# Will this change to a Trainium2 kernel pass its check?

The kernel runs 3 model parts in a row (bertb, ebf, cerebras) on the 8 cores of one Trainium2 chip. It is written with Tile and Bass and kept as a source tree under src/, which a build step joins into one file. The check builds it, runs it in the instruction-level simulator with the race detector on, and compares the outputs with a reference. The source before the change passes.

## The change

~~~diff
--- a/src/bertb/attend.py
+++ b/src/bertb/attend.py
@@ -4,7 +4,7 @@
 from src.common import exchange
 from src.common.mm import accumulate
 from src.common.types import ACT, ALU, AX
-CHUNKS = (("a", 0, 256), ("a", 256, 512), ("a", 768, 512), ("b", 256, 480), ("b", 0, 256))
+CHUNKS = (("a", 1024, 256), ("a", 512, 512), ("b", 256, 480), ("a", 0, 512), ("b", 0, 256))
 KEYS = ((0, 512), (512, 512), (1024, 256))
 N_KEY = T // 128
 N_UNIT = sum(-(-q // 128) for _, _, q in CHUNKS)
@@ -85,9 +85,11 @@
     num, rinv = k.arena.bank(mix_bank(c), 64, nq), t["rinv"][:, 0:nq]
     nc.vector.wait_ge(s.act, n.act + 2 * c + 2)
     if head == "a":
+        if q0 == 0:
+            nc.vector.wait_ge(s.pool, n.pool + 1)
         nc.vector.tensor_tensor(t["mixa"][:, q0 : q0 + nq], num, rinv, ALU.mult).then_inc(att["mv"], 1)
         return
-    dve = n.dve + 2 * (c - 3)
+    dve = n.dve + 2 * (c // 2 - 1)
     for half in range(2):
         nc.vector.tensor_scalar(t["kept"][:, half, 0:nq], rinv, t["par"][0:64, 1 - half : 2 - half], None, ALU.mult).then_inc(s.dve, 1)
     for half in range(2):
@@ -122,7 +124,8 @@
     nc.scalar.preload_act_table_set("natural_log_exp_and_others")
     nc.scalar.wait_ge(s.pe, n.pe)
     nc.vector.wait_ge(s.pe, n.pe)
-    nc.vector.memset(k.t["mixa"][:, T:], 0.0)
+    for edge in (slice(SEG0 - 4, SEG0), slice(T, T + 8)):
+        nc.vector.memset(k.t["mixa"][:, edge], 0.0)
     for c in range(3):
         for piece in PIECES[4 * c : 4 * c + 4]:
             run(k, (score, *piece))
@@ -144,7 +147,7 @@
                 inverse(k, n, c - 1)
                 mix(k, n, c - 1)
             for item in ahead(c, i):
-                if item == (score, 3, 0, 0):
+                if item == (score, 2, 0, 0):
                     nc.tensor.wait_ge(s.dve, n.dve)
                 run(k, item)
             if i == 6 and c + 1 < len(CHUNKS):
@@ -156,21 +159,24 @@
     inverse(k, n, c)
     mix(k, n, c)
     return n._replace(act=n.act + 2 * len(CHUNKS), dve=n.dve + 4)
-def send_a(k, n):
+def send_segs(k, n):
     nc, s, t = k.nc, k.s, k.t
+    nc.gpsimd.wait_ge(s.att["mv"], 2)
+    nc.gpsimd.wait_ge(s.pool, n.pool)
+    segs = windows(t["mixa"], SEG0 - 4, 40).rearrange("p (g r) q -> p g r q", g=3)
+    nc.gpsimd.tensor_copy(t["send"][0:64, :, 64:].rearrange("p r (g q) -> p g r q", g=3), segs).then_inc(s.pool, 1)
     nc.gpsimd.wait_ge(s.att["mv"], 3)
-    nc.gpsimd.wait_ge(s.pool, n.pool)
-    send = t["send"][0:64]
-    nc.gpsimd.tensor_copy(send[:, :, 0:64], t["mixa"][:, 0:SEG0].rearrange("p (r q) -> p r q", r=8)).then_inc(s.pool, 1)
-    segs = windows(t["mixa"], SEG0 - 4, 40).rearrange("p (g r) q -> p g r q", g=3)
-    nc.gpsimd.tensor_copy(send[:, :, 64:].rearrange("p r (g q) -> p g r q", g=3), segs).then_inc(s.pool, 1)
-    nc.gpsimd.wait_ge(s.pool, n.pool + 2)
-    scatter(k, slice(0, 64), "mix0a")
-    return n._replace(pool=n.pool + 2)
-def send_b(k):
-    k.nc.gpsimd.wait_ge(k.s.att["mv"], len(CHUNKS))
-    scatter(k, slice(64, 128), "mix0b")
-def scatter(k, rows, sem):
-    t = k.t
-    exchange.scatter(k, t["recv"][rows, :, 0:LOC], t["send"][rows].rearrange("p r q -> p (r q)"), sem, "R p (S f) -> S p R f")
+    nc.gpsimd.wait_ge(s.pool, n.pool + 1)
+    scatter(k, slice(64, LOC), "mix0a")
+    return n._replace(pool=n.pool + 1)
+def send_rest(k, n):
+    nc, s, t = k.nc, k.s, k.t
+    nc.gpsimd.wait_ge(s.att["mv"], 4)
+    nc.gpsimd.tensor_copy(t["send"][0:64, :, 0:64], t["mixa"][:, 0:SEG0].rearrange("p (r q) -> p r q", r=8)).then_inc(s.pool, 1)
+    nc.gpsimd.wait_ge(s.att["mv"], 5)
+    nc.gpsimd.wait_ge(s.pool, n.pool + 1)
+    scatter(k, slice(0, 64), "mix0b")
+    return n._replace(pool=n.pool + 1)
+def scatter(k, cols, sem):
+    exchange.scatter(k, k.t["recv"][:, :, cols], k.t["send"][:, :, cols], sem, "R p S f -> S p R f")
 
--- a/src/bertb/ffn.py
+++ b/src/bertb/ffn.py
@@ -1,7 +1,7 @@
 from src.bertb.config import LOC, WIDE
 from src.bertb.plan import ATT, B_DOWN, B_O
 from src.common import stream
-from src.common.mm import accumulate, pair, warm
+from src.common.mm import accumulate, pair
 from src.common.types import ACT
 from src.common.vec import column
 COLS = (slice(0, 64), slice(64, WIDE))
@@ -31,11 +31,9 @@
     wo = [k.u[f"bertb_wo{h}"] for h in range(2)]
     for w in wo:
         stream.arrived(nc.tensor, s, w)
-    warm(k, 5, 10)
-    nc.tensor.wait_ge(s.rx["mix0a"], 16)
-    nc.tensor.wait_ge(s.rx["mix0b"], 16)
     nc.tensor.wait_ge(s.pool, n.pool)
     for i in ORDER:
+        nc.tensor.wait_ge(s.rx["mix0b" if i == 0 else "mix0a"], 16)
         for r in range(8):
             for b, ps in enumerate(halves(k, i, 2 * i)):
                 w = wo[r % 2].tensor[:, r // 2, 384 * b : 384 * b + 384]
@@ -66,14 +64,16 @@
             accumulate(nc, ps, [(t["ones"][:, 0:m], bias)], stop=False)
             for c in range(3):
                 accumulate(nc, ps[:, 128 * c : 128 * c + 128], [(t["x1T"][:, 3 * b + c, COLS[i]], t["ident"][:])], start=False, stop=False)
-    for h in range(24):
-        w = k.u[f"bertb_down{h // 6}"]
-        if h % 6 == 0:
-            stream.arrived(nc.tensor, s, w)
-        nc.tensor.wait_ge(s.act, n.act + h + 1)
-        for i in ORDER:
+    for i in ORDER:
+        for h in range(24):
+            w = k.u[f"bertb_down{h // 6}"]
+            if i == ORDER[0]:
+                if h % 6 == 0:
+                    stream.arrived(nc.tensor, s, w)
+                nc.tensor.wait_ge(s.act, n.act + h + 1)
             for b, ps in enumerate(halves(k, i, 4 + 2 * i)):
-                op = accumulate(nc, ps, [(t["hidT"][:, h, COLS[i]], w.tensor[:, h % 6, 384 * b : 384 * b + 384])], start=False, stop=h == 23)
+                part = w.tensor[:, h % 6, 384 * b : 384 * b + 384]
+                op = accumulate(nc, ps, [(t["hidT"][:, h, COLS[i]], part)], start=False, stop=h == 23)
             if h == 23 or (h % 6 == 5 and i == ORDER[1]):
                 op.then_inc(s.pe, 1)
     return n._replace(pe=n.pe + 29, act=n.act + 24)
--- a/src/bertb/plan.py
+++ b/src/bertb/plan.py
@@ -57,6 +57,6 @@
         out.append(Unit(f"bertb_up{b}", [128, 6, 768], by_chunks(src, 3), PE_UP + 6 * b + 6))
     for b in range(4):
         src = down[768 * b : 768 * b + 768, :].rearrange("(k p) n -> p k n", p=128)
-        out.append(Unit(f"bertb_down{b}", [128, 6, D], by_chunks(src, 3), PE_DOWN + b + 1 + b // 3))
+        out.append(Unit(f"bertb_down{b}", [128, 6, D], by_chunks(src, 3), PE_DOWN + b + 2))
     return out
 
--- a/src/ebf/plan.py
+++ b/src/ebf/plan.py
@@ -38,7 +38,7 @@
             ("gated", [128, 12, MID], BF16, 22112),
             ("pairT", [128, 12, MID], BF16, 24576),
             ("mT", [128, 12, 128], BF16, 15392),
-            ("ones_f", [128, 128], F32, 27328),
+            ("ones_f", [128, 128], F32, 74592),
             ("prob", [128, 2, D], BF16, 29344),
             ("probT", [128, 2, 6, 128], BF16, 32416),
             ("key_all", [128, 8, 6, OWN], BF16, 35648),
@@ -56,7 +56,7 @@
             ("y1", [OWN, D], BF16, 61184),
             ("hand_all", [128, 8, 6, 32], BF16, 62720),
             ("max_sum", [LOC, 24], F32, 28320),
-            ("sel", [LOC, 128], BF16, 27040),
+            ("sel", [LOC, 128], BF16, 74336),
             ("ha_own", [128, 6, 128], BF16, 68672),
             ("xhat3", [32, D], BF16, 54080),
             ("hand_own", [128, 6, 32], BF16, 58496),
--- a/src/schedule.py
+++ b/src/schedule.py
@@ -26,24 +26,26 @@
         t = consts.tensors(arena) | bertb_plan.tensors(arena) | ebf_plan.tensors(arena) | cer_plan.tensors(arena)
         shapes = {"y0": [1280, 768], "y1": [768, 768], "y1_all": [256, 768], "xpad": [264, 768], "pbpad": [12, ebf_plan.PB]}
         dram = {name: nc.dram_tensor(f"{name}_rows", shape, BF16) for name, shape in shapes.items()}
-        pid = nc.sync.partition_id()
-        units = stream.place(arena, bertb_plan.units(ins) + ebf_plan.units(ins, dram["pbpad"], pid) + cer_plan.units(ins, pid))
-        k = Kernel(nc, sems.alloc(tc), t, units, arena, ins, dram)
+        k = Kernel(nc, sems.alloc(tc), t, {}, arena, ins, dram)
         done = {(k.s.done, 1): [dram["y0"][:]], (k.s.done, 2): [dram["y1"][:]], (k.s.done, 3): [t["y2_all0"][:]]}
-        rest = [x[:] for name, x in t.items() if name != "y2_all0"] + [u.tensor[:] for u in units.values()]
-        done[k.s.done, 4] = rest + [arena.psum[:]] + [dram[x][:] for x in ("y1_all", "xpad", "pbpad")]
+        rest = done[k.s.done, 4] = [x[:] for name, x in t.items() if name != "y2_all0"] + [arena.psum[:]]
+        rest += [dram[x][:] for x in ("y1_all", "xpad", "pbpad")]
         with tc.tile_critical(name="stack", done=done):
+            first_loads(k)
+            pid = nc.sync.partition_id()
+            k.u.update(stream.place(arena, bertb_plan.units(ins) + ebf_plan.units(ins, dram["pbpad"], pid) + cer_plan.units(ins, pid)))
+            rest += [u.tensor[:] for u in k.u.values()]
             n = bertb(k, pid)
             n = ebf(k, n, pid)
             cerebras(k, n, pid)
         store(tc, outs, dram, t)
+def first_loads(k):
+    load.first_sync(k)
+    load.first_act(k)
+    consts.load_id(k.nc, k.s, k.t)
 def bertb(k, pid):
     nc, s, t = k.nc, k.s, k.t
-    n = Counts()
-    consts.load_id(nc, s, t)
-    load.first_act(k)
-    load.first_sync(k)
-    n = consts.emit(nc, s, n, t)
+    n = consts.emit(nc, s, Counts(), t)
     load.first_pool(k)
     load.rows_sync(k)
     load.own_sync(k, pid)
@@ -54,8 +56,8 @@
     n = project.frames(k, n)
     n = project.emit(k, n)
     n = attend.emit(k, n)
-    n = attend.send_a(k, n)
-    attend.send_b(k)
+    n = attend.send_segs(k, n)
+    n = attend.send_rest(k, n)
     n = ffn.pads(k, n)
     load.late_sync(k)
     ebf_load.rows(k, n.pool)
@@ -69,7 +71,7 @@
     before_up = n
     ffn.up(k, n)
     n = ffn.down(k, before_up)
-    n = norms.norm_m1(k, n, bertb_plan.PE_END - 1)
+    n = norms.norm_m1(k, n, bertb_plan.PE_DOWN + 1)
     return taps.select(k, n)
 def ebf(k, n, pid):
     n = norm_in.emit(k, n)
~~~

## Review

The diff changes CHUNKS in src/bertb/attend.py and replaces send_a and send_b there, so the counts of mv, pool and dve in that file decide several waits. Which instructions of attend.py increment or wait on these semaphores, in which engine order, and how do PIECES, mix and ahead depend on the order of CHUNKS?

~~~text
$ cat -n src/bertb/attend.py | sed -n '1,80p'
1	from src.bertb import project
2	from src.bertb.config import LOC, SEG0, T
3	from src.bertb.project import windows
4	from src.common import exchange
5	from src.common.mm import accumulate
6	from src.common.types import ACT, ALU, AX
7	CHUNKS = (("a", 0, 256), ("a", 256, 512), ("a", 768, 512), ("b", 256, 480), ("b", 0, 256))
8	KEYS = ((0, 512), (512, 512), (1024, 256))
9	N_KEY = T // 128
10	N_UNIT = sum(-(-q // 128) for _, _, q in CHUNKS)
11	RING = 4
12	def units(c):
13	    _, q0, nq = CHUNKS[c]
14	    return [(q0 + u, min(128, nq - u)) for u in range(0, nq, 128)]
15	def unit0(c):
16	    return sum(len(units(i)) for i in range(c))
17	def mix_bank(c):
18	    return 7 - c % 2
19	def score(k, c, u, piece):
20	    nc, att = k.nc, k.s.att
21	    head, (q, m) = CHUNKS[c][0], units(c)[u]
22	    key, n = KEYS[piece]
23	    j = 3 * (unit0(c) + u) + piece
24	    ps = k.arena.bank(j % 3, m, n)
25	    pair = (k.t[f"q{head}"][:, q : q + m], k.t[f"k{head}"][:, key : key + n])
26	    accumulate(nc, ps, [pair], after=(att["mx"], j - 2) if j >= 3 else None).then_inc(att["sc"], 1)
27	    nc.vector.wait_ge(att["sc"], j + 1)
28	    nc.vector.tensor_reduce(k.t["pm"][0:m, j % 12 : j % 12 + 1], ps, AX.X, ALU.max).then_inc(att["mx"], 1)
29	def negate(k, c, u):
30	    nc, att = k.nc, k.s.att
31	    m, g = units(c)[u][1], unit0(c) + u
32	    nc.vector.wait_ge(att["mx"], 3 * g + 3)
33	    if g >= 8:
34	        nc.vector.wait_ge(att["rw"], g - 7)
35	    nc.vector.tensor_reduce(k.t["nm"][0:m, g % 8 : g % 8 + 1], k.t["pm"][0:m, 3 * g % 12 : 3 * g % 12 + 3], AX.X, ALU.max, negate=True).then_inc(att["nm"], 1)
36	def turn(k, c, u):
37	    nc, att = k.nc, k.s.att
38	    m, g = units(c)[u][1], unit0(c) + u
39	    nc.tensor.wait_ge(att["nm"], g + 1)
40	    if u == 0 and c >= 2:
41	        nc.tensor.wait_ge(att["mv"], c - 1)
42	    row = k.arena.bank(mix_bank(c), 1, m, 128 * u, row0=64)
43	    nc.tensor.matmul(row, k.t["nm"][0:m, g % 8 : g % 8 + 1], k.t["ident"][0:m, 0:m], start=True, stop=True).then_inc(att["rw"], 1)
44	def row_copy(k, c):
45	    head, q0, nq = CHUNKS[c]
46	    k.nc.scalar.wait_ge(k.s.att["rw"], unit0(c + 1))
47	    k.nc.scalar.copy(k.t[f"q{head}"][64:65, q0 : q0 + nq], k.arena.bank(mix_bank(c), 1, nq, row0=64)).then_inc(k.s.att["rc"], 1)
48	def turned(k, e):
49	    nc, att = k.nc, k.s.att
50	    c, i = e // N_KEY, e % N_KEY
51	    head, q0, nq = CHUNKS[c]
52	    if i == 0:
53	        nc.tensor.wait_ge(att["rc"], c + 1)
54	    keys, queries = k.t[f"k{head}"][:, 128 * i : 128 * i + 128], k.t[f"q{head}"][:, q0 : q0 + nq]
55	    accumulate(nc, k.arena.bank(3 + e % 3, 128, nq), [(keys, queries)], after=(att["ex"], e - 2) if e >= 3 else None).then_inc(att["st"], 1)
56	def exponential(k, c, i):
57	    nc, att = k.nc, k.s.att
58	    nq, e = CHUNKS[c][2], N_KEY * c + i
59	    nc.scalar.wait_ge(att["st"], e + 1)
60	    if e >= RING:
61	        nc.scalar.wait_ge(att["av"], e - RING + 1)
62	    nc.scalar.activation(out=k.t["pt"][:, e % RING, 0:nq], in_=k.arena.bank(3 + e % 3, 128, nq), func=ACT.Exp).then_inc(att["ex"], 1)
63	def product(k, c, i):
64	    nc, att = k.nc, k.s.att
65	    head, _, nq = CHUNKS[c]
66	    e = N_KEY * c + i
67	    values, exps = k.t["vab"][:, i, "ab".index(head), :], k.t["pt"][:, e % RING, 0:nq]
68	    accumulate(
69	        nc, k.arena.bank(mix_bank(c), 128, nq), [(values, exps)], start=i == 0, stop=i == N_KEY - 1, after=(att["ex"], e + 1)
70	    ).then_inc(att["av"], 1)
71	def log_sum(k, n, c):
72	    nc, s, att, t = k.nc, k.s, k.s.att, k.t
73	    nq = CHUNKS[c][2]
74	    nc.scalar.wait_ge(att["av"], N_KEY * (c + 1))
75	    if c:
76	        nc.scalar.wait_ge(att["mv"], c)
77	    nc.scalar.activation(out=t["rinv"][:, 0:nq], in_=k.arena.bank(mix_bank(c), 64, nq, row0=64), func=ACT.Ln).then_inc(s.act, 1)
78	def inverse(k, n, c):
79	    rinv = k.t["rinv"][:, 0 : CHUNKS[c][2]]
80	    k.nc.scalar.wait_ge(k.s.act, n.act + 2 * c + 1)
~~~

Lines 1-80 showed that units, banks and counts follow the index c, that turn waits on mv for c-1 at line 41, and that log_sum waits on mv at line 76; mix, PIECES and ahead were not shown there. What do the remaining lines of src/bertb/attend.py, which the hunks of the diff edit, show of mix, the score order and the dve counts?

~~~text
$ cat -n src/bertb/attend.py | sed -n '81,160p'
81	    k.nc.scalar.activation(out=rinv, in_=rinv, func=ACT.Exp, scale=-1.0).then_inc(k.s.act, 1)
82	def mix(k, n, c):
83	    nc, s, att, t = k.nc, k.s, k.s.att, k.t
84	    head, q0, nq = CHUNKS[c]
85	    num, rinv = k.arena.bank(mix_bank(c), 64, nq), t["rinv"][:, 0:nq]
86	    nc.vector.wait_ge(s.act, n.act + 2 * c + 2)
87	    if head == "a":
88	        nc.vector.tensor_tensor(t["mixa"][:, q0 : q0 + nq], num, rinv, ALU.mult).then_inc(att["mv"], 1)
89	        return
90	    dve = n.dve + 2 * (c - 3)
91	    for half in range(2):
92	        nc.vector.tensor_scalar(t["kept"][:, half, 0:nq], rinv, t["par"][0:64, 1 - half : 2 - half], None, ALU.mult).then_inc(s.dve, 1)
93	    for half in range(2):
94	        nc.vector.wait_ge(s.dve, dve + 1 + half)
95	        out = t["send"][64:128]
96	        if q0 == 0:
97	            out, by = out[:, :, 32 * half : 32 * half + 32], lambda ap: ap.rearrange("p (r q) -> p r q", r=8)
98	        else:
99	            out = out[:, :, 64:].rearrange("p r (g q) -> p g r q", g=3)[:, :, :, 20 * half : 20 * half + 20]
100	            by = lambda ap: ap.rearrange("p (g r q) -> p g r q", g=3, r=8)
101	        op = nc.vector.tensor_tensor(out, by(num), by(t["kept"][:, half, 0:nq]), ALU.mult)
102	    op.then_inc(att["mv"], 1)
103	PIECES = [(c, u, piece) for c in range(len(CHUNKS)) for u in range(len(units(c))) for piece in range(3)]
104	EARLY = 12
105	def step(j):
106	    return (j - EARLY) * 25 // 30 if j < 42 else 26 + (j - 42) * 3 // 2
107	def ahead(c, i):
108	    out = [(score, *PIECES[j]) for j in range(EARLY, len(PIECES)) if step(j) == N_KEY * c + i]
109	    if i in (5, 6) and c + 1 < len(CHUNKS):
110	        u = len(units(c + 1))
111	        out += [(turn, c + 1, j) for j in range(u) if (j == u - 1) == (i == 6)]
112	    return out
113	def run(k, item):
114	    item[0](k, *item[1:])
115	    if item[0] is score and item[3] == 2:
116	        negate(k, *item[1:3])
117	def emit(k, n):
118	    nc, s = k.nc, k.s
119	    nc.tensor.wait_ge(s.act, n.act)
120	    nc.tensor.wait_ge(s.dve, n.dve)
121	    nc.tensor.wait_ge(s.pool, 12)
122	    nc.scalar.preload_act_table_set("natural_log_exp_and_others")
123	    nc.scalar.wait_ge(s.pe, n.pe)
124	    nc.vector.wait_ge(s.pe, n.pe)
125	    nc.vector.memset(k.t["mixa"][:, T:], 0.0)
126	    for c in range(3):
127	        for piece in PIECES[4 * c : 4 * c + 4]:
128	            run(k, (score, *piece))
129	        project.values(k, n, c)
130	    turn(k, 0, 0)
131	    turn(k, 0, 1)
132	    row_copy(k, 0)
133	    n = project.half_of_b(k, n)
134	    nc.tensor.wait_ge(s.act, n.act + 3)
135	    n = n._replace(pe=n.pe + 3, act=n.act + 3)
136	    for e in range(3):
137	        turned(k, e)
138	    for c in range(len(CHUNKS)):
139	        for i in range(N_KEY):
140	            exponential(k, c, i)
141	            if i == 1 and c:
142	                log_sum(k, n, c - 1)
143	            if i == 3 and c:
144	                inverse(k, n, c - 1)
145	                mix(k, n, c - 1)
146	            for item in ahead(c, i):
147	                if item == (score, 3, 0, 0):
148	                    nc.tensor.wait_ge(s.dve, n.dve)
149	                run(k, item)
150	            if i == 6 and c + 1 < len(CHUNKS):
151	                row_copy(k, c + 1)
152	            product(k, c, i)
153	            if N_KEY * c + i + 3 < N_KEY * len(CHUNKS):
154	                turned(k, N_KEY * c + i + 3)
155	    log_sum(k, n, c)
156	    inverse(k, n, c)
157	    mix(k, n, c)
158	    return n._replace(act=n.act + 2 * len(CHUNKS), dve=n.dve + 4)
159	def send_a(k, n):
160	    nc, s, t = k.nc, k.s, k.t
~~~

Lines 81-160 answered the dve question (line 90 gives offsets 0 and 2 for chunks 3 and 4; the line that the diff puts in its place gives 0 and 2 for chunks 2 and 4) and showed memset and mix writing mixa. Open hazards: earlier writes to mixa and send over a live tile, a zeroed halo, PE counts in down, moved ones_f and sel. Where does src/bertb/plan.py, edited by the diff, place mixa, send, recv and their neighbours, and what are the PE counts?

~~~text
$ cat -n src/bertb/plan.py | sed -n '1,62p'
1	from concourse import bass
2	from src.bertb.config import D, HALF, LOC, T, WIDE
3	from src.common import arena as A
4	from src.common.stream import Unit, by_chunks
5	from src.common.types import BF16, F32
6	PAD = T + 8
7	def tensors(arena):
8	    first = [
9	        ("xs", [128, 10, D], BF16, 0),
10	        ("xT", [128, 6, PAD], BF16, 15360),
11	        ("wkqv", [128, 3, 6, 192], BF16, 30816),
12	        ("ka", [128, T], BF16, 42336),
13	        ("kb", [128, T], BF16, 44896),
14	        ("qa", [128, T], BF16, 47456),
15	        ("qbn", [64, PAD], BF16, 50016),
16	        ("qb", [128, 8 * HALF], BF16, 52608),
17	        ("vab", [128, 10, 2, 128], BF16, 54080),
18	        ("recv", [128, 8, WIDE], BF16, 59200),
19	        ("rows0", [128, 2112], BF16, 62272),
20	        ("own", [120, 2, D], BF16, 67136),
21	        ("gm_bm", [120, 2, D], BF16, 70208),
22	        ("pm", [128, 12], F32, 73280),
23	        ("nm", [128, 16], BF16, 73344),
24	        ("y0a", [128, 384], BF16, 73568),
25	        ("y0b", [120, D], BF16, 75104),
26	    ]
27	    over_xs = [
28	        ("pt", [128, 4, 512], BF16, 0),
29	        ("mixa", [64, PAD], BF16, 4096),
30	        ("send", [128, 8, LOC], BF16, 6688),
31	        ("rinv", [64, 512], F32, 9632),
32	        ("kept", [64, 2, 480], F32, 11680),
33	    ]
34	    ffn = [
35	        ("zhat0", [128, 384], BF16, 15392),
36	        ("zhat1", [120, D], BF16, 16896),
37	        ("x1T", [128, 6, WIDE], BF16, 18432),
38	        ("hidT", [128, 24, WIDE], BF16, 20736),
39	        ("tmp0", [128, 384], F32, 15392),
40	        ("gm_bm0", [128, 2, 384], BF16, 33024),
41	        ("tmp1", [120, D], F32, 29952),
42	    ]
43	    return A.table(arena, A.WORK, A.END, first + over_xs + ffn)
44	PE_PROJECT, PE_ATTEND, PE_VEC, PE_OUT, PE_NORM, PE_UP, PE_DOWN, PE_END = 0, 16, 19, 22, 24, 28, 52, 57
45	ATT = {"sc": 48, "mx": 48, "nm": 16, "rw": 16, "rc": 5, "st": 50, "ex": 50, "av": 50, "mv": 5}
46	B_KQV, B_O, B_DOWN = 0, 576, 1344
47	def units(ins):
48	    wo, up, down = ins["bertb_w_o"], ins["bertb_w_up"], ins["bertb_w_down"]
49	    lo, hi = slice(0, 64), slice(64, 128)
50	    out = []
51	    for h in range(2):
52	        a = bass.AP(wo, 128 * h * D, [[D, 64], [192 * D, 4], [1, D]])
53	        b = bass.AP(wo, 64 * D, [[D, 64], [192 * D, 4], [1, D]])
54	        out.append(Unit(f"bertb_wo{h}", [128, 4, D], [(lo, a), (hi, b)], PE_NORM))
55	    for b in range(4):
56	        src = up[:, 768 * b : 768 * b + 768].rearrange("(k p) n -> p k n", p=128)
57	        out.append(Unit(f"bertb_up{b}", [128, 6, 768], by_chunks(src, 3), PE_UP + 6 * b + 6))
58	    for b in range(4):
59	        src = down[768 * b : 768 * b + 768, :].rearrange("(k p) n -> p k n", p=128)
60	        out.append(Unit(f"bertb_down{b}", [128, 6, D], by_chunks(src, 3), PE_DOWN + b + 1 + b // 3))
61	    return out
~~~

Lines 7-44 answered the placement: mixa 4096, send 6688 and pt overlie xs, y0a begins at 73568 and y0b at 75104, hidT is at 20736, and PE_DOWN is 52 against PE_END 57. Does src/bertb/ffn.py, whose down loop the diff turns round, give ORDER, the banks in halves, the pads of recv and the five increments that PE_DOWN needs?

~~~text
$ cat -n src/bertb/ffn.py | sed -n '1,80p'
1	from src.bertb.config import LOC, WIDE
2	from src.bertb.plan import ATT, B_DOWN, B_O
3	from src.common import stream
4	from src.common.mm import accumulate, pair, warm
5	from src.common.types import ACT
6	from src.common.vec import column
7	COLS = (slice(0, 64), slice(64, WIDE))
8	ORDER = (1, 0)
9	def halves(k, i, bank):
10	    if i:
11	        return [pair(k.arena, bank, 128)[:, b] for b in range(2)]
12	    return [k.arena.bank(bank, 64, 384, row0=64 * b) for b in range(2)]
13	def pads(k, n):
14	    k.nc.gpsimd.memset(k.t["rows1"][:], 0.0).then_inc(k.s.pool, 1)
15	    for name in ("recv", "x1T", "hidT"):
16	        k.nc.gpsimd.memset(k.t[name][:, :, LOC:], 0.0).then_inc(k.s.pool, 1)
17	    return n._replace(pool=n.pool + 4)
18	def residual(k):
19	    nc, s, t = k.nc, k.s, k.t
20	    nc.tensor.wait_ge(s.first["own"], 64)
21	    nc.tensor.wait_ge(s.first["rows0"], 32)
22	    nc.tensor.wait_ge(s.att["mx"], ATT["mx"])
23	    for i in ORDER:
24	        rows, m = ((64, 64), (120, 128))[i]
25	        for b, ps in enumerate(halves(k, i, 2 * i)):
26	            part = slice(384 * b, 384 * b + 384)
27	            accumulate(nc, ps, [(t["ident"][0:rows, 0:m], t["own"][0:rows, i, part])], stop=False)
28	            accumulate(nc, ps, [(t["ones"][:, 0:m], t["rows0"][:, B_O + 384 * b : B_O + 384 * b + 384])], start=False, stop=False)
29	def project(k, n):
30	    nc, s, t = k.nc, k.s, k.t
31	    wo = [k.u[f"bertb_wo{h}"] for h in range(2)]
32	    for w in wo:
33	        stream.arrived(nc.tensor, s, w)
34	    warm(k, 5, 10)
35	    nc.tensor.wait_ge(s.rx["mix0a"], 16)
36	    nc.tensor.wait_ge(s.rx["mix0b"], 16)
37	    nc.tensor.wait_ge(s.pool, n.pool)
38	    for i in ORDER:
39	        for r in range(8):
40	            for b, ps in enumerate(halves(k, i, 2 * i)):
41	                w = wo[r % 2].tensor[:, r // 2, 384 * b : 384 * b + 384]
42	                op = accumulate(nc, ps, [(t["recv"][:, r, COLS[i]], w)], start=False, stop=r == 7)
43	        op.then_inc(s.pe, 1)
44	    return n._replace(pe=n.pe + 2)
45	def up(k, n):
46	    nc, s, t = k.nc, k.s, k.t
47	    nc.tensor.wait_ge(s.dve, n.dve)
48	    nc.tensor.wait_ge(s.act, n.act)
49	    for h in range(24):
50	        w = k.u[f"bertb_up{h // 6}"]
51	        if h % 6 == 0:
52	            stream.arrived(nc.tensor, s, w)
53	        ps, free = k.arena.bank(h % 4, 128, LOC), (s.act, n.act + h - 3) if h >= 4 else None
54	        weights = lambda c: w.tensor[:, c, 128 * (h % 6) : 128 * (h % 6) + 128]
55	        accumulate(nc, ps, [(weights(c), t["x1T"][:, c, 0:LOC]) for c in range(6)], after=free).then_inc(s.pe, 1)
56	        nc.scalar.wait_ge(s.pe, n.pe + h + 1)
57	        bias = t["vec"][:, column("bertb_b_up") + h : column("bertb_b_up") + h + 1]
58	        nc.scalar.activation(out=t["hidT"][:, h, 0:LOC], in_=ps, func=ACT.Gelu_apprx_tanh, bias=bias).then_inc(s.act, 1)
59	    return n._replace(pe=n.pe + 24, act=n.act + 24)
60	def down(k, n):
61	    nc, s, t = k.nc, k.s, k.t
62	    for i in ORDER:
63	        m = (64, 128)[i]
64	        for b, ps in enumerate(halves(k, i, 4 + 2 * i)):
65	            bias = t["rows0"][:, B_DOWN + 384 * b : B_DOWN + 384 * b + 384]
66	            accumulate(nc, ps, [(t["ones"][:, 0:m], bias)], stop=False)
67	            for c in range(3):
68	                accumulate(nc, ps[:, 128 * c : 128 * c + 128], [(t["x1T"][:, 3 * b + c, COLS[i]], t["ident"][:])], start=False, stop=False)
69	    for h in range(24):
70	        w = k.u[f"bertb_down{h // 6}"]
71	        if h % 6 == 0:
72	            stream.arrived(nc.tensor, s, w)
73	        nc.tensor.wait_ge(s.act, n.act + h + 1)
74	        for i in ORDER:
75	            for b, ps in enumerate(halves(k, i, 4 + 2 * i)):
76	                op = accumulate(nc, ps, [(t["hidT"][:, h, COLS[i]], w.tensor[:, h % 6, 384 * b : 384 * b + 384])], start=False, stop=h == 23)
77	            if h == 23 or (h % 6 == 5 and i == ORDER[1]):
78	                op.then_inc(s.pe, 1)
79	    return n._replace(pe=n.pe + 29, act=n.act + 24)
~~~

Lines 60-79 answered the count: the first order now gives one increment, the second gives four at h of 5, 11, 17 and 23, so the five of PE_DOWN to PE_END remain, and COLS[1] is finished at PE_DOWN+1. Which pe values do norm_m1 and its two halves in src/bertb/norms.py wait for, and which tiles do they write while PE still reads hidT?

~~~text
$ cat -n src/bertb/norms.py | sed -n '1,80p'
1	from src.bertb.config import EPS
2	from src.common import norm, transpose
3	from src.common.mm import cols, halves, pair, warm
4	from src.common.types import ALU
5	from src.common.vec import column
6	def stats0(k, n, ps, shift):
7	    nc, s, stat = k.nc, k.s, k.t["stat"]
8	    nc.vector.bn_stats(out=stat[:, 0:6], in_=ps).then_inc(s.dve, 1)
9	    nc.vector.wait_ge(s.dve, n.dve + 1)
10	    nc.vector.tensor_copy(stat[0:64, 6:12], stat[64:128, 0:6]).then_inc(s.dve, 1)
11	    nc.vector.wait_ge(s.dve, n.dve + 2)
12	    two = stat[0:64, 0:12].rearrange("p (a b) -> p a b", a=2)
13	    nc.vector.bn_aggr(out=stat[0:64, norm.MEAN : norm.VAR + 1], in_=two).then_inc(s.dve, 1)
14	    norm.rstd(nc, s, n.dve + 3, n.pool, stat, 64, 0, EPS, k.t["par"])
15	    if shift:
16	        norm.shift_op(nc, s, n.pool + 2, stat, 64, 0)
17	    nc.vector.wait_ge(s.pool, n.pool + 2 + shift)
18	    last = norm.SHIFT if shift else norm.RSTD
19	    nc.vector.tensor_copy(stat[64:128, norm.MEAN : last + 1], stat[0:64, norm.MEAN : last + 1]).then_inc(s.dve, 1)
20	def norm_a(k, n):
21	    nc, s, t = k.nc, k.s, k.t
22	    gain, bias = cols(t["vec"], column("bertb_g_a"), 6), cols(t["vec"], column("bertb_b_a"), 6)
23	    x1, x0 = pair(k.arena, 2, 120), k.arena.bank(0, 128, 384)
24	    nc.vector.wait_ge(s.pe, n.pe - 1)
25	    norm.stats(nc, s, n.dve, n.pool, x1, t["stat"], 120, 16, EPS, t["par"], shift=False)
26	    norm.apply(nc, s, n.dve + 3, n.pool + 2, halves(t["zhat1"][:]), x1, t["stat"], 120, 16)
27	    nc.vector.wait_ge(s.pe, n.pe)
28	    stats0(k, n._replace(dve=n.dve + 4, pool=n.pool + 2), x0, True)
29	    nc.scalar.wait_ge(s.dve, n.dve + 8)
30	    norm.normalize(nc, s, t["zhat0"][:], x0, t["stat"], 128, 0)
31	    warm(k, 1, 5)
32	    nc.tensor.wait_ge(s.dve, n.dve + 4)
33	    transpose.to_psum(nc, s, k.arena, t["zhat1"], t["ident"], 120, (4, 5))
34	    outs = [t["x1T"][:, c, 64:184] for c in range(6)]
35	    nc.vector.wait_ge(s.pe, n.pe + 1)
36	    transpose.out_dve(nc, s, k.arena, outs, gain, bias, 120, 4)
37	    nc.scalar.wait_ge(s.pe, n.pe + 2)
38	    transpose.out_act(nc, s, k.arena, outs, gain, bias, 120, 5)
39	    warm(k, 1, 7)
40	    nc.tensor.wait_ge(s.act, n.act + 1)
41	    for c in range(3):
42	        op = nc.tensor.transpose(k.arena.bank16(6 + c // 2, 128, 128, 128 * (c % 2)), t["zhat0"][:, 128 * c : 128 * c + 128], t["ident"][:])
43	        if c:
44	            op.then_inc(s.pe, 1)
45	    for b in range(2):
46	        nc.vector.wait_ge(s.pe, n.pe + 3 + b)
47	        for c in ((0, 1), (2,))[b]:
48	            for half in range(2):
49	                src = k.arena.bank16(6 + b, 128, 64, 128 * (c % 2) + 64 * half)
50	                chunk = c + 3 * half
51	                nc.vector.tensor_scalar(t["x1T"][:, chunk, 0:64], src, gain[chunk], bias[chunk], ALU.mult, ALU.add).then_inc(s.dve, 1)
52	    return n._replace(dve=n.dve + 17, pool=n.pool + 5, act=n.act + 4, pe=n.pe + 4)
53	def norm_m1(k, n, pe):
54	    nc, s, t = k.nc, k.s, k.t
55	    ps = pair(k.arena, 6, 120)
56	    nc.vector.wait_ge(s.first["bcast"], 32)
57	    nc.vector.wait_ge(s.pe, pe)
58	    norm.stats(nc, s, n.dve, n.pool, ps, t["stat"], 120, 16, EPS, t["par"], shift=False)
59	    nc.vector.wait_ge(s.dve, n.dve + 3)
60	    scale(k, n._replace(dve=n.dve + 3, pool=n.pool + 2), halves(t["tmp1"][:]), ps, halves(t["gm_bm"][:, 0, :]), t["stat"][0:120, 16:32])
61	    nc.vector.scalar_tensor_tensor(
62	        t["y0b"][:], t["tmp1"][:], t["stat"][0:120, 16 + norm.RSTD : 17 + norm.RSTD], t["gm_bm"][:, 1, :], ALU.mult, ALU.add
63	    ).then_inc(s.dve, 1)
64	    return n._replace(dve=n.dve + 5, pool=n.pool + 2)
65	def norm_m0(k, n, pe):
66	    nc, s, t = k.nc, k.s, k.t
67	    ps = k.arena.bank(4, 128, 384)
68	    nc.vector.wait_ge(s.first["bcast0"], 64)
69	    nc.vector.wait_ge(s.pe, pe)
70	    stats0(k, n, ps, False)
71	    nc.vector.wait_ge(s.dve, n.dve + 4)
72	    scale(k, n._replace(dve=n.dve + 4, pool=n.pool + 2), t["tmp0"][:], ps, t["gm_bm0"][:, 0, :], t["stat"][:, 0:16])
73	    rstd = t["stat"][:, norm.RSTD : norm.RSTD + 1]
74	    nc.vector.scalar_tensor_tensor(t["y0a"][:], t["tmp0"][:], rstd, t["gm_bm0"][:, 1, :], ALU.mult, ALU.add).then_inc(s.dve, 1)
75	    return n._replace(dve=n.dve + 6, pool=n.pool + 2)
76	def scale(k, n, tmp, ps, gain, stat):
77	    nc, s = k.nc, k.s
78	    nc.vector.scalar_tensor_tensor(tmp, ps, stat[:, norm.MEAN : norm.MEAN + 1], gain, ALU.subtract, ALU.mult).then_inc(s.dve, 1)
79	    nc.vector.wait_ge(s.dve, n.dve + 1)
80	    nc.vector.wait_ge(s.pool, n.pool)
~~~

Lines 53-64 answered it: norm_m1 waits for first["bcast"], for the pe count it is given and for dve, reads banks 6 and 7 and writes tmp1 at 29952, y0b at 75104 and stat, while down still reads hidT. taps.select in src/schedule.py receives the counts of norm_m1. What does src/bertb/taps.py read and write after PE_DOWN+1?

~~~text
$ cat -n src/bertb/taps.py | sed -n '1,70p'
cat: src/bertb/taps.py: No such file or directory
~~~

No such file lies under src/bertb, so those lines did not answer what select reads and writes. The diff moves sel and ones_f and schedule.py names taps. Where in src are sel, ones_f, tmp1, y0a and y0b named, and where are taps.select and norm_m0 called?

~~~text
$ grep -rnE '"sel"|ones_f|"tmp1"|"y0a"|"y0b"|taps|norm_m0|def select|7[345][0-9]{3}\)|^    return A.table|(WORK|END|STREAM|CONST[A-Z]*) *=|(WORK|END), ' src
src/ebf/norm_in.py:7:    x = t["y0b"][:]
src/ebf/merge.py:48:        accumulate(nc, ps, [(t["sel"][:], t["y0b"][:, part])], stop=False)
src/ebf/gate.py:60:    accumulate(nc, rstd, [(t["ones_f"][0:LOC, :], t["diag_g"][:])]).then_inc(s.pe, 1)
src/ebf/plan.py:13:PE_ATTEND = PE_SCALE + 1
src/ebf/plan.py:20:PE_END = PE_HAND + 2
src/ebf/plan.py:24:    diagonals = A.table(arena, A.DIAG, A.WORK, [("dg7", [128, 12, 7, 128], BF16, 0), ("dg3", [128, 12, 3, 128], BF16, 21504)])
src/ebf/plan.py:26:        arena, A.WORK, A.END,
src/ebf/plan.py:41:            ("ones_f", [128, 128], F32, 27328),
src/ebf/plan.py:59:            ("sel", [LOC, 128], BF16, 27040),
src/ebf/conv.py:6:def taps(k, pe, dve, g, bank):
src/ebf/taps.py:9:    diagonals(k, "dg7", column("ebf_taps"), 7)
src/ebf/taps.py:12:    mid = k.t["vec"][:, column("ebf_merge_taps") + 12 : column("ebf_merge_taps") + 24]
src/ebf/taps.py:15:    diagonals(k, "dg3", column("ebf_merge_taps"), 3)
src/ebf/taps.py:17:def select(k, n):
src/ebf/taps.py:18:    k.nc.gpsimd.memset(k.t["ones_f"][:], 1.0).then_inc(k.s.pool, 1)
src/ebf/taps.py:19:    for name, first in (("sel", OWN), ("ha_own", OWN), ("qT", LOC)):
src/ebf/taps.py:22:    k.nc.gpsimd.tensor_copy(k.t["sel"][:, 0:OWN].rearrange("p (g q) -> p g q", g=3), own(k.t["ident"][0:LOC, 0:LOC])).then_inc(k.s.pool, 1)
src/ebf/taps.py:34:def diagonals(k, out, first, taps):
src/ebf/taps.py:35:    t, shape = k.t, [128, taps, 128]
src/ebf/taps.py:37:        tap = t["vec"][:, first + c : first + c + 12 * (taps - 1) + 1 : 12]
src/ebf/attend.py:82:            conv.taps(k, n.pe, n.dve, 0, 7)
src/ebf/attend.py:84:            conv.taps(k, n.pe + 2, n.dve + 1, 1, 7)
src/ebf/attend.py:86:            conv.taps(k, n.pe + 3, n.dve + 2, 2, 7)
src/schedule.py:17:from src.ebf import gate, hand, merge, mlp, norm_in, taps
src/schedule.py:67:    n = taps.gate(k, n)
src/schedule.py:68:    n = taps.merge(k, n)
src/schedule.py:73:    return taps.select(k, n)
src/schedule.py:79:    n = taps.prob_rows(k, n)
src/schedule.py:80:    n = norms.norm_m0(k, n, bertb_plan.PE_END)
src/schedule.py:88:    n = taps.late_pads(k, n)
src/common/arena.py:5:CONST = BASE + N_SLOT * SLOT
src/common/arena.py:9:WORK = DIAG + DIAG_BYTES
src/common/arena.py:10:END = 229344
src/common/consts.py:5:    return A.table(
src/common/vec.py:5:    ("ebf_g_s", 12), ("ebf_b_s", 12), ("ebf_taps", 84), ("ebf_b_mup", 12), (None, 8),
src/common/vec.py:6:    ("ebf_merge_taps", 36), ("cerebras_g_a", 12), ("cerebras_b_a", 12), ("cerebras_g_m", 12), ("cerebras_b_m", 12),
src/cerebras/plan.py:8:PE_ATTEND = PE_PROJECT + 6
src/cerebras/plan.py:14:PE_END = PE_SUM + 2
src/cerebras/plan.py:17:    return A.table(
src/cerebras/plan.py:18:        arena, A.WORK, A.END,
(53 lines in all)
~~~

The grep answered that src/schedule.py line 73 calls select, that src/ebf/taps.py line 17 defines it, that it memsets ones_f on gpsimd, and that norm_m0 comes at line 80. Where in src/ebf/plan.py do qT, ha_own and the other tiles lie against hidT, y0a and y0b, beside the moved ones_f and sel?

~~~text
$ cat -n src/ebf/plan.py | sed -n '9,84p'
9	PE_VALUES = PE_KEYS + 6
10	PE_GATE = PE_VALUES + 2
11	PE_QUERIES = PE_GATE + 26
12	PE_SCALE = PE_QUERIES + 6
13	PE_ATTEND = PE_SCALE + 1
14	PE_PROJECT = PE_ATTEND + 7
15	PE_MERGE = PE_PROJECT + 8
16	PE_NORM_M = PE_MERGE + 4
17	PE_UP = PE_NORM_M + 3
18	PE_DOWN = PE_UP + 12
19	PE_HAND = PE_DOWN + 1
20	PE_END = PE_HAND + 2
21	B_V, B_MERGE, B_DOWN = 0, 768, 1536
22	PB = 1552
23	def tensors(arena):
24	    diagonals = A.table(arena, A.DIAG, A.WORK, [("dg7", [128, 12, 7, 128], BF16, 0), ("dg3", [128, 12, 3, 128], BF16, 21504)])
25	    return diagonals | A.table(
26	        arena, A.WORK, A.END,
27	        [
28	            ("rows1", [128, 2304], BF16, 0),
29	            ("mixn", [128, D], BF16, 4608),
30	            ("mixT1", [128, 6, LOC], BF16, 6144),
31	            ("aT", [128, 12, LOC], BF16, 9632),
32	            ("uT", [128, 12, LOC], BF16, 12512),
33	            ("cT", [128, 12, LOC], BF16, 15392),
34	            ("sq", [128, 12, LOC], BF16, 18272),
35	            ("mean_g", [128, LOC], F32, 21152),
36	            ("var_g", [LOC, 2], F32, 21632),
37	            ("diag_g", [LOC, LOC], F32, 27840),
38	            ("gated", [128, 12, MID], BF16, 22112),
39	            ("pairT", [128, 12, MID], BF16, 24576),
40	            ("mT", [128, 12, 128], BF16, 15392),
41	            ("ones_f", [128, 128], F32, 27328),
42	            ("prob", [128, 2, D], BF16, 29344),
43	            ("probT", [128, 2, 6, 128], BF16, 32416),
44	            ("key_all", [128, 8, 6, OWN], BF16, 35648),
45	            ("value_all", [128, 6, D], BF16, 44864),
46	            ("xhat", [LOC, D], BF16, 54080),
47	            ("haT", [128, 6, LOC], BF16, 55616),
48	            ("hgT", [128, 6, LOC], BF16, 57056),
49	            ("key_own", [128, 6, OWN], BF16, 58496),
50	            ("value_own", [OWN, D], BF16, 59648),
51	            ("qT", [128, 6, 128], BF16, 61184),
52	            ("x2", [OWN, D], BF16, 65792),
53	            ("xhat2", [OWN, D], BF16, 67328),
54	            ("h2T", [128, 6, OWN], BF16, 68864),
55	            ("hid1T", [128, 12, 128], BF16, 18464),
56	            ("y1", [OWN, D], BF16, 61184),
57	            ("hand_all", [128, 8, 6, 32], BF16, 62720),
58	            ("max_sum", [LOC, 24], F32, 28320),
59	            ("sel", [LOC, 128], BF16, 27040),
60	            ("ha_own", [128, 6, 128], BF16, 68672),
61	            ("xhat3", [32, D], BF16, 54080),
62	            ("hand_own", [128, 6, 32], BF16, 58496),
63	        ],
64	    )
65	def units(ins, pbpad, pid):
66	    w = lambda name, c0, c1: ins[f"ebf_w_{name}"][:, c0:c1].rearrange("(k p) n -> p k n", p=128)
67	    rows = lambda name, r0, r1: ins[f"ebf_w_{name}"][r0:r1, :].rearrange("(k p) n -> p k n", p=128)
68	    out = [
69	        Unit("ebf_k", [128, 6, D], by_chunks(w("k", 0, D), 3), PE_VALUES),
70	        Unit("ebf_v", [128, 6, D], by_chunks(w("v", 0, D), 3), PE_GATE),
71	    ]
72	    for b, done in ((2, 6), (3, 12), (0, 19), (1, 26)):
73	        out.append(Unit(f"ebf_in{b}", [128, 6, D], by_chunks(w("in", D * b, D * b + D), 3), PE_GATE + done))
74	    out.append(Unit("ebf_q", [128, 6, D], by_chunks(w("q", 0, D), 3), PE_SCALE))
75	    for b in range(2):
76	        window = lambda q: bass.AP(pbpad, pid * -32 + (736 - 256 * (2 - q) + 6 * b * PB), [[1, 40], [PB, 6], [1, D]])
77	        parts = [(slice(40 * q, 40 * q + 40), window(q)) for q in range(3)]
78	        out.append(Unit(f"ebf_bias{b}", [LOC, 6, D], parts[0:2], PE_ATTEND + 2 + 4 * b, parts[2]))
79	    for b in range(2):
80	        out.append(Unit(f"ebf_out{b}", [128, 6, D], by_chunks(rows("out", D * b, D * b + D), 3), PE_PROJECT))
81	    out.append(Unit("ebf_o", [128, 6, D], by_chunks(w("o", 0, D), 3), PE_MERGE))
82	    for b in range(2):
83	        out.append(Unit(f"ebf_merge{b}", [128, 6, D], by_chunks(rows("merge", D * b, D * b + D), 3), PE_NORM_M))
84	    for b in range(2):
~~~

Lines 28-60 answered it: qT begins at 61184, ha_own at 68672, and sel and ones_f now fill 74336 to 75104, from the end of y0a to y0b. A new hazard: prob at 29344 crosses the tail of hidT, which ends at 29952 if WIDE is 192. What do select and prob_rows in src/ebf/taps.py write, on which engine, behind which waits?

~~~text
$ cat -n src/ebf/taps.py | sed -n '1,60p'
1	from src.common.types import ALU
2	from src.common.vec import column
3	from src.ebf.config import LOC, OWN, own
4	def gate(k, n):
5	    k.nc.gpsimd.wait_ge(k.s.dve, n.dve)
6	    k.nc.gpsimd.wait_ge(k.s.pool, n.pool)
7	    b_q = k.t["vec"][:, column("ebf_b_q") : column("ebf_b_q") + 6]
8	    k.nc.gpsimd.tensor_scalar(b_q, b_q, 0.125, None, ALU.mult).then_inc(k.s.pool, 1)
9	    diagonals(k, "dg7", column("ebf_taps"), 7)
10	    return n._replace(pool=n.pool + 13)
11	def merge(k, n):
12	    mid = k.t["vec"][:, column("ebf_merge_taps") + 12 : column("ebf_merge_taps") + 24]
13	    k.nc.gpsimd.tensor_scalar(mid, mid, 1.0, None, ALU.add).then_inc(k.s.pool, 1)
14	    k.nc.gpsimd.wait_ge(k.s.pool, n.pool + 1)
15	    diagonals(k, "dg3", column("ebf_merge_taps"), 3)
16	    return n._replace(pool=n.pool + 13)
17	def select(k, n):
18	    k.nc.gpsimd.memset(k.t["ones_f"][:], 1.0).then_inc(k.s.pool, 1)
19	    for name, first in (("sel", OWN), ("ha_own", OWN), ("qT", LOC)):
20	        k.nc.gpsimd.memset(k.t[name][..., first:], 0.0).then_inc(k.s.pool, 1)
21	    k.nc.gpsimd.wait_ge(k.s.pool, n.pool + 4)
22	    k.nc.gpsimd.tensor_copy(k.t["sel"][:, 0:OWN].rearrange("p (g q) -> p g q", g=3), own(k.t["ident"][0:LOC, 0:LOC])).then_inc(k.s.pool, 1)
23	    return n._replace(pool=n.pool + 5)
24	def prob_rows(k, n):
25	    k.nc.gpsimd.wait_ge(k.s.pool, n.pool)
26	    k.nc.gpsimd.memset(k.t["prob"][96:128], 0.0).then_inc(k.s.pool, 1)
27	    k.nc.gpsimd.wait_ge(k.s.pool, n.pool + 1)
28	    return n._replace(pool=n.pool + 1)
29	def late_pads(k, n):
30	    k.nc.gpsimd.wait_ge(k.s.dve, n.dve)
31	    for name in ("mT", "hid1T"):
32	        k.nc.gpsimd.memset(k.t[name][:, :, OWN:], 0.0).then_inc(k.s.pool, 1)
33	    return n._replace(pool=n.pool + 2)
34	def diagonals(k, out, first, taps):
35	    t, shape = k.t, [128, taps, 128]
36	    for c in range(12):
37	        tap = t["vec"][:, first + c : first + c + 12 * (taps - 1) + 1 : 12]
38	        eye = t["ident"][:].unsqueeze(1).broadcast_to(shape)
39	        k.nc.gpsimd.tensor_tensor(t[out][:, c], eye, tap.unsqueeze(2).broadcast_to(shape), ALU.mult).then_inc(k.s.pool, 1)
~~~

Lines 17-28 answered it: on gpsimd, select adds five pool increments and prob_rows memsets prob rows 96 to 128 after waiting for pool alone. At 29344 that can meet hidT reads of the second half of down. What stands in src/schedule.py between select and prob_rows?

~~~text
$ cat -n src/schedule.py | sed -n '17,96p'
17	from src.ebf import gate, hand, merge, mlp, norm_in, taps
18	from src.ebf import load as ebf_load
19	from src.ebf import output as ebf_output
20	from src.ebf import plan as ebf_plan
21	from src.ebf import project as ebf_project
22	def run(tc, ins, outs):
23	    nc = tc.nc
24	    with ExitStack() as stack:
25	        arena = A.Arena(nc, stack)
26	        t = consts.tensors(arena) | bertb_plan.tensors(arena) | ebf_plan.tensors(arena) | cer_plan.tensors(arena)
27	        shapes = {"y0": [1280, 768], "y1": [768, 768], "y1_all": [256, 768], "xpad": [264, 768], "pbpad": [12, ebf_plan.PB]}
28	        dram = {name: nc.dram_tensor(f"{name}_rows", shape, BF16) for name, shape in shapes.items()}
29	        pid = nc.sync.partition_id()
30	        units = stream.place(arena, bertb_plan.units(ins) + ebf_plan.units(ins, dram["pbpad"], pid) + cer_plan.units(ins, pid))
31	        k = Kernel(nc, sems.alloc(tc), t, units, arena, ins, dram)
32	        done = {(k.s.done, 1): [dram["y0"][:]], (k.s.done, 2): [dram["y1"][:]], (k.s.done, 3): [t["y2_all0"][:]]}
33	        rest = [x[:] for name, x in t.items() if name != "y2_all0"] + [u.tensor[:] for u in units.values()]
34	        done[k.s.done, 4] = rest + [arena.psum[:]] + [dram[x][:] for x in ("y1_all", "xpad", "pbpad")]
35	        with tc.tile_critical(name="stack", done=done):
36	            n = bertb(k, pid)
37	            n = ebf(k, n, pid)
38	            cerebras(k, n, pid)
39	        store(tc, outs, dram, t)
40	def bertb(k, pid):
41	    nc, s, t = k.nc, k.s, k.t
42	    n = Counts()
43	    consts.load_id(nc, s, t)
44	    load.first_act(k)
45	    load.first_sync(k)
46	    n = consts.emit(nc, s, n, t)
47	    load.first_pool(k)
48	    load.rows_sync(k)
49	    load.own_sync(k, pid)
50	    vec.load(nc, s, k.ins, t["vec_rows"])
51	    cer_load.columns(k, pid)
52	    ebf_load.position_bias(k)
53	    stream.load(nc, s, [u for u in k.u.values() if u.after <= bertb_plan.PE_OUT])
54	    n = project.frames(k, n)
55	    n = project.emit(k, n)
56	    n = attend.emit(k, n)
57	    n = attend.send_a(k, n)
58	    attend.send_b(k)
59	    n = ffn.pads(k, n)
60	    load.late_sync(k)
61	    ebf_load.rows(k, n.pool)
62	    ffn.residual(k)
63	    n = vec.transpose(nc, s, n, k.arena, t["vec_rows"], t["ident"], t["vec"], 4)
64	    n = ffn.project(k, n)
65	    stream.load(nc, s, [u for u in k.u.values() if bertb_plan.PE_OUT < u.after <= ebf_plan.PE_ATTEND])
66	    n = norms.norm_a(k, n)
67	    n = taps.gate(k, n)
68	    n = taps.merge(k, n)
69	    before_up = n
70	    ffn.up(k, n)
71	    n = ffn.down(k, before_up)
72	    n = norms.norm_m1(k, n, bertb_plan.PE_END - 1)
73	    return taps.select(k, n)
74	def ebf(k, n, pid):
75	    n = norm_in.emit(k, n)
76	    n = ebf_project.keys(k, n)
77	    n = ebf_project.values(k, n)
78	    ebf_project.send(k, n)
79	    n = taps.prob_rows(k, n)
80	    n = norms.norm_m0(k, n, bertb_plan.PE_END)
81	    output.send(k, n)
82	    n = gate.up(k, n)
83	    n = ebf_project.queries(k, n)
84	    queries = n
85	    n = gate.scale(k, n)
86	    ebf_attend.begin(k, queries._replace(pe=n.pe))
87	    n = gate.gains(k, n)
88	    n = taps.late_pads(k, n)
89	    n = ebf_attend.emit(k, n)
90	    n = cer_load.zero(k, n)
91	    cer_load.rows(k, n, pid)
92	    stream.load(k.nc, k.s, [u for u in k.u.values() if u.after > ebf_plan.PE_ATTEND])
93	    n = merge.project(k, n)
94	    n = merge.emit(k, n)
95	    n = fold.bias_column(k, n)
96	    n = mlp.norm_m(k, n)
~~~

Lines 74-80 answered that norm_in, keys, values and ebf_project.send stand before prob_rows. In the diff emit zeroes mixa just before SEG0 and send_segs copies it to the halo of the first segment. Which lines of src mask the columns outside the segment, where are exchange.scatter and half_of_b defined, and what does ebf_project.send wait for?

~~~text
$ grep -rnE 'mask|edge|halo|valid|t\["par"\]\[|def scatter|R p S f|def half_of_b|def windows|gpsimd\.wait_ge\(.*(act|dve)|affine_select|pid [<=>*+]|-32' src
src/ebf/output.py:4:    k.nc.gpsimd.wait_ge(k.s.dve, n.dve)
src/ebf/output.py:5:    k.nc.gpsimd.wait_ge(k.s.act, n.act)
src/ebf/hand.py:8:    nc.gpsimd.wait_ge(s.dve, n.dve)
src/ebf/hand.py:9:    nc.gpsimd.wait_ge(s.act, n.act)
src/ebf/hand.py:25:    nc.gpsimd.wait_ge(s.dve, n.dve + 1)
src/ebf/project.py:48:        nc.gpsimd.wait_ge(s.dve, n.dve - 3 + i)
src/ebf/project.py:49:        nc.gpsimd.wait_ge(s.act, n.act - 3 + 2 * i)
src/ebf/project.py:53:    nc.gpsimd.wait_ge(s.dve, n.dve)
src/ebf/project.py:54:    nc.gpsimd.wait_ge(s.act, n.act)
src/ebf/merge.py:38:    for side, edge in ((2, slice(0, 1)), (3, slice(MID - 1, MID))):
src/ebf/merge.py:39:        nc.vector.tensor_scalar(t["pairT"][:, :, edge], t["pairT"][:, :, edge], t["par"][:, side : side + 1], None, ALU.mult).then_inc(s.dve, 1)
src/ebf/gate.py:52:    nc.gpsimd.wait_ge(s.dve, n.dve + 4)
src/ebf/gate.py:53:    nc.gpsimd.tensor_tensor(t["var_g"][:, 1:2], t["var_g"][:, 0:1], t["par"][0:LOC, 4:5], ALU.pow).then_inc(s.pool, 1)
src/ebf/gate.py:75:    for side, edge in ((2, slice(0, 4)), (3, slice(LOC - 4, LOC))):
src/ebf/gate.py:76:        nc.vector.tensor_scalar(t["uT"][:, :, edge], t["uT"][:, :, edge], t["par"][:, side : side + 1], None, ALU.mult).then_inc(s.dve, 1)
src/ebf/plan.py:76:        window = lambda q: bass.AP(pbpad, pid * -32 + (736 - 256 * (2 - q) + 6 * b * PB), [[1, 40], [PB, 6], [1, D]])
src/ebf/taps.py:5:    k.nc.gpsimd.wait_ge(k.s.dve, n.dve)
src/ebf/taps.py:30:    k.nc.gpsimd.wait_ge(k.s.dve, n.dve)
src/schedule.py:29:        pid = nc.sync.partition_id()
src/schedule.py:113:    n = cer_load.masks(k, n)
src/common/norm.py:15:    nc.gpsimd.wait_ge(s.dve, dve)
src/common/consts.py:26:    nc.vector.memset(t["par"][:, 4:5], -0.5).then_inc(s.dve, 1)
src/common/consts.py:31:        nc.gpsimd.affine_select(
src/common/exchange.py:4:def scatter(k, out, in_, sem, pattern):
src/common/exchange.py:13:        mask = groups.get_dma_mask_from_physical(arm.pa.phys, phys)
src/common/exchange.py:16:                out_ap=out, in_ap=in_, remote_sem=k.s.rx[sem], local_sem=k.s.sent, pid=to.pnc, routing_id=to.rid, dma_engine_mask=mask
src/cerebras/output.py:4:    k.nc.gpsimd.wait_ge(k.s.dve, n.dve)
src/cerebras/output.py:5:    k.nc.gpsimd.wait_ge(k.s.act, n.act)
src/cerebras/mlp.py:69:        nc.gpsimd.wait_ge(s.dve, n.dve + 2 * i + 2)
src/cerebras/mlp.py:70:        nc.gpsimd.wait_ge(s.act, n.act + 2 * i + 2)
src/cerebras/project.py:30:    nc.vector.tensor_scalar(t["qb2"][:], t["qb_raw"][:, 0:128], t["par"][:, 1:2], None, ALU.mult).then_inc(s.dve, 1)
src/cerebras/project.py:32:    nc.vector.scalar_tensor_tensor(t["qb2"][:], t["qb_raw"][:, 128:256], t["par"][:, 0:1], t["qb2"][:], ALU.mult, ALU.add).then_inc(s.dve, 1)
src/cerebras/plan.py:29:            ("mask", [128, 3, T], BF16, 28448),
src/cerebras/attend.py:14:        accumulate(nc, k.arena.bank(u, 128, T), [(t["ident"][:], t["mask"][:, MASKS[u], :]), (q, t["kc"][:, a, :])]).then_inc(s.pe, 1)
src/cerebras/attend.py:37:        nc.gpsimd.wait_ge(s.dve, n.dve + dve)
src/cerebras/load.py:13:    k.nc.gpsimd.wait_ge(k.s.dve, n.dve)
src/cerebras/load.py:23:def masks(k, n):
src/cerebras/load.py:24:    nc, s, mask, par = k.nc, k.s, k.t["mask"], k.t["par"]
src/cerebras/load.py:25:    nc.gpsimd.memset(mask[:, 0:2, :], 0.0).then_inc(s.pool, 1)
src/cerebras/load.py:28:        nc.gpsimd.affine_select(
(53 lines in all)
~~~

The grep answered that gate.py line 75 and merge.py line 38 scale the edge columns by par, that ebf/project.py lines 48-54 make gpsimd wait for dve and act, and that src/common/exchange.py line 4 defines scatter; it did not show the start of half_of_b. Does a tile of src/cerebras/plan.py lie in 74336 to 75104, where sel and ones_f moved?

~~~text
$ cat -n src/cerebras/plan.py | sed -n '14,74p'
14	PE_END = PE_SUM + 2
15	B_V, B_O, B_DOWN = 0, 256, 448
16	def tensors(arena):
17	    return A.table(
18	        arena, A.WORK, A.END,
19	        [
20	            ("hx", [128, 6, T], BF16, 0),
21	            ("ba2", [128, 12], BF16, 35488),
22	            ("bqk2", [128, 4], F32, 35520),
23	            ("rows2", [128, 640], BF16, 9632),
24	            ("kc", [128, 2, T], BF16, 10912),
25	            ("qa2", [128, T], BF16, 11936),
26	            ("qb_raw", [128, T], BF16, 12448),
27	            ("qb2", [128, 128], BF16, 12960),
28	            ("vc", [128, 2, T], BF16, 13216),
29	            ("mask", [128, 3, T], BF16, 28448),
30	            ("prob2", [128, 3, T], BF16, 14240),
31	            ("prob2T", [128, 3, 2, 128], BF16, 15776),
32	            ("mix_own", [128, 384], BF16, 17312),
33	            ("xs2", [128, 2, COLS], BF16, 18080),
34	            ("row_own", [128, 2, COLS + 12], BF16, 18848),
35	            ("soft", [128, 8], F32, 19680),
36	            ("mix_all", [128, 8, 384], BF16, 19712),
37	            ("row_all", [128, 8, 2, COLS + 12], BF16, 25856),
38	            ("xhat4", [128, 2, D], BF16, 32416),
39	            ("y2_all0", [128, D], BF16, 32416),
40	            ("y2_all1", [128, D], BF16, 35488),
41	            ("h4T", [128, 12, T], BF16, 38560),
42	            ("hid4T", [128, 6, T], BF16, 44704),
43	            ("part", [128, 2, D], BF16, 47776),
44	            ("sum_all", [128, 8, 2, COLS], BF16, 53920),
45	            ("y2", [128, 2, COLS], BF16, 60064),
46	        ],
47	    )
48	def units(ins, pid):
49	    heads = slice(None)
50	    out = []
51	    for i, name in enumerate("kqv"):
52	        w = ins[f"cerebras_w_{name}"]
53	        a = w[:, bass.ds(pid % 2 * 256, 128)].rearrange("(k p) n -> p k n", p=128)
54	        b = w[:, 128:256].rearrange("(k p) n -> p k n", p=128)
55	        parts = [((heads, heads, slice(0, 128)), a), ((heads, heads, slice(128, 256)), b)]
56	        out.append(Unit(f"cerebras_{name}", [128, 12, 256], parts, PE_PROJECT + 2 * i + 2))
57	    rows = lambda name: ins[f"cerebras_w_{name}"][:, :].rearrange("(k p) n -> p k n", p=128)
58	    out.append(Unit("cerebras_o", [128, 12, COLS], by_chunks(rows("o"), 6), PE_NORM))
59	    for b in range(2):
60	        out.append(Unit(f"cerebras_up{b}", [128, 6, HID], by_chunks(rows("up")[:, 6 * b : 6 * b + 6], 3), PE_DOWN))
61	    for b in range(2):
62	        out.append(Unit(f"cerebras_down{b}", [128, 6, 768], by_chunks(rows("down")[:, :, 768 * b : 768 * b + 768], 3), PE_SUM))
63	    return out
~~~

No tile start in src/cerebras/plan.py lies above 60064, y2's, and its shape depends on COLS, a size that was not read; it likely ends far below 74336. Weighed as open: half_of_b, the reading of done by Tile, slot reuse in stream, the body of scatter. Does the check of the changed kernel pass?

## Verdict

1. The change reorders CHUNKS, sends segments first, finishes COLS[1] of down early and moves sel, ones_f and the first loads.
2. mixa: the vector memset follows the pe wait at attend.py line 124. Chunk 3 overwrites the zeroed edge after n.pool+1, which the segment copy raises; that copy needs mv 2 from chunks 0 and 1, so no cycle. The scatters wait for mv 3 and 5. The dve offsets stay 0 and 2.
3. The zeroed halo: gate.py lines 75-76 and merge.py lines 38-39 scale the edge columns by par, likely zero at the outer ends.
4. down: one increment after COLS[1], then four at h of 5, 11, 17 and 23, again five up to PE_END. norm_m1 waits for the first. Down units 0 to 2 are released one count later and unit 3 at PE_DOWN+5 as before, each after its second reading.
5. The main risk: select now runs while PE reads hidT from 20736. The old sel (27040) and ones_f (27328) lay in it; the new ones fill 74336 to 75104 between y0a (73568+768) and y0b. qT and ha_own lie above it, tmp1 starts at 29952. prob_rows follows ebf_project.send, whose gpsimd waits (ebf/project.py lines 48-54) likely follow down.
6. Still open: half_of_b before the b scores, Tile's reading of the extended done list, slot reuse in stream and the scatter body. They likely hold, so the kernel likely passes.

Forecast: passes.

## The check

~~~text
tile_stack_bertb_ebf_cerebras.py: 43 modules, 2054 lines
Relative error of output 0 in the simulator: 3.541e-03
Relative error of output 1 in the simulator: 5.658e-03
Relative error of output 2 in the simulator: 6.468e-03
1 passed
~~~

## What the pass rests on

The check passed with errors of 3.541e-03, 5.658e-03 and 6.468e-03, which answers the question and not the reason. The safety rests likely most on ones_f at 74592, since 27328 lies in hidT (20736 onwards). Which code in lib/concourse reports RaceCondition and which reports bytes written through another tensor, so that the kind of failure can be forecast?

~~~text
$ grep -rnE 'potentially conflicting|RaceCondition|race_detect|uninitialized' lib/concourse
(library or docs, not printed)
~~~

The grep answered in part: race_detector.pyi names RaceCondition at line 41 and, among its subclasses, SemaphoreRace at line 42 and PsumBankConflict at line 44, and bass_interp.py line 579 flushes race-detector batches; the check on bytes of another tensor was not shown. The trial puts ones_f alone back at 27328, inside hidT. Does the second pass of down then meet the memset of select, and which check reports it?

The offset 74592 keeps ones_f out of hidT. select memsets ones_f on gpsimd after norm_m1, which now waits for only the first increment of down, so PE still has to read hidT through COLS[0]. At 27328 the 512 bytes of ones_f meet hidT at h 17 and 18 (20736 plus 384 a step, WIDE likely 192). Nothing that was read orders this memset after those reads, so the second pass should find ones_f bytes in hidT.

~~~diff
--- a/src/ebf/plan.py
+++ b/src/ebf/plan.py
@@ -38,7 +38,7 @@
             ("gated", [128, 12, MID], BF16, 22112),
             ("pairT", [128, 12, MID], BF16, 24576),
             ("mT", [128, 12, 128], BF16, 15392),
-            ("ones_f", [128, 128], F32, 74592),
+            ("ones_f", [128, 128], F32, 27328),
             ("prob", [128, 2, D], BF16, 29344),
             ("probT", [128, 2, 6, 128], BF16, 32416),
             ("key_all", [128, 8, 6, OWN], BF16, 35648),
~~~

The run should fail at a PE matmul of down in src/bertb/ffn.py that reads hidT, likely with the message that hidT is potentially conflicting with ones_f, otherwise with RaceCondition between that read and the gpsimd memset.

~~~text
tile_stack_bertb_ebf_cerebras.py: 43 modules, 2054 lines
E   concourse.bass_interp.WorkerRaceCondition: Worker process crashed during simulation: 1 (exit code 1), 2 (exit code 1), 3 (exit code 1), 4 (exit code 1), 5 (exit code 1), 6 (exit code 1), 7 (exit code 1), 8 (exit code 1)
E   Worker 1 raised bass_rust.RaceCondition: Single-core race (core 0)
E   READ(timed_kernel/hidT_129) without proper synchronization with prior op WRITE(timed_kernel/ones_f_148) which is Pool instruction #61, but this READ is only synchronized with Pool instructions through #32.
E   Prior Instruction I-1759 :  PL Memset out=[dt.float32@timed_kernel/ones_f_148_set:[[128, 128], [1, 128]]] mode=Const constant=1065353216  update:S[pool]++1 layer=timed_kernel
E   Current Instruction I-1730 :  PE Matmult out=[dt.float32@psum_set+2048:[[4096, 64], [1, 384]]] in=[dt.bfloat16@timed_kernel/bertb_down2_217_set+3840:[[4608, 128], [1, 384]], dt.bfloat16@timed_kernel/hidT_129_set+3264:[[4608, 128], [1, 64]]] start_tensor_calc=False stop_tensor_calc=False tile_size=(128, 64) tile_position=(0, 0)  layer=timed_kernel
E   Prior WRITE AP: PhysicalAccessPattern(ap=[[128, 128], [1, 128]], offset=0, dtype=dt.float32, dynamic_ap_info=None, memref='timed_kernel/ones_f_148', memsetref='timed_kernel/ones_f_148_set', shape_register=None, bass_ap=None)
E   Current READ AP: PhysicalAccessPattern(ap=[[4608, 128], [1, 64]], offset=3264, dtype=dt.bfloat16, dynamic_ap_info=None, memref='timed_kernel/hidT_129', memsetref='timed_kernel/hidT_129_set', shape_register=None, bass_ap=None)
E   Shadow view of prior WRITE:1050
E   Shadow view of current READ:1068
E   Prior Instruction Traceback:
E     File "test_sim_stack_bertb_ebf_cerebras.py", line 1161, in test_tile_stack_bertb_ebf_cerebras
E       _rtest()
E     File "test_sim_stack_bertb_ebf_cerebras.py", line 867, in test_tile_stack_bertb_ebf_cerebras
E       _ret = tile_stack_bertb_ebf_cerebras_kernel(tc, ins, outs)
E     File "src/main.py:15, in tile_stack_bertb_ebf_cerebras_kernel
E       schedule__run(tc, ins, outs)
E     File "src/schedule.py:38, in schedule__run
E       n = schedule__bertb(k, pid)
E     File "src/schedule.py:75, in schedule__bertb
E       return ebf_taps__select(k, n)
E     File "src/ebf/taps.py:18, in ebf_taps__select
E       k.nc.gpsimd.memset(k.t["ones_f"][:], 1.0).then_inc(k.s.pool, 1)
E   Current Instruction Traceback:
E     File "test_sim_stack_bertb_ebf_cerebras.py", line 1161, in test_tile_stack_bertb_ebf_cerebras
E       _rtest()
E     File "test_sim_stack_bertb_ebf_cerebras.py", line 867, in test_tile_stack_bertb_ebf_cerebras
E       _ret = tile_stack_bertb_ebf_cerebras_kernel(tc, ins, outs)
E     File "src/main.py:15, in tile_stack_bertb_ebf_cerebras_kernel
E       schedule__run(tc, ins, outs)
E     File "src/schedule.py:38, in schedule__run
E       n = schedule__bertb(k, pid)
E     File "src/schedule.py:73, in schedule__bertb
E       n = bertb_ffn__down(k, before_up)
E     File "src/bertb/ffn.py:76, in bertb_ffn__down
E       op = common_mm__accumulate(nc, ps, [(t["hidT"][:, h, bertb_ffn__COLS[i]], part)], start=False, stop=h == 23)
E     File "src/common/mm.py:3, in common_mm__accumulate
E       op = nc.tensor.matmul(out, lhsT, rhs, start=start and i == 0, stop=stop and i == len(pairs) - 1)
E   caused by RuntimeError: in instruction I-1730: OpDebugInfo(OpDebugInfoData { op_name: None, tensorizer_id: None, filename: Some("tile_stack_bertb_ebf_cerebras.py"), lineno: Some(218), bass_funcname: Some("common_mm__accumulate"), kernel_name: Some("test_tile_stack_bertb_ebf_cerebras:timed_kernel"), 
E   (The other workers' errors are in this exception's `raised`, and on stderr.)
1 failed
~~~

## Why

In src/bertb/ffn.py the changed down finishes COLS[1] first, and norm_m1 waits for that pe count, PE_DOWN+1. select in src/ebf/taps.py then memsets ones_f on gpsimd while reads of hidT through COLS[0] are not ordered before it. The change passes with ones_f at 74592 in src/ebf/plan.py; with ones_f alone back at 27328, inside hidT, the run ended in RaceCondition between that memset, Pool instruction #61, and a down matmul reading hidT at offset 3264, synchronized with Pool only through #32. The runs do not isolate the move of sel, the mixa waits or the increments of down. In these runs, ones_f held where its bytes missed the hidT reads still unordered with its memset, and failed where they met.

Read before the verdict: src/bertb/attend.py:1-80, src/bertb/attend.py:81-160, src/bertb/plan.py:1-62, src/bertb/ffn.py:1-80, src/bertb/norms.py:1-80, src/bertb/taps.py:1-70, src/ebf/plan.py:9-84, src/ebf/taps.py:1-60, src/schedule.py:17-96, src/cerebras/plan.py:14-74.
